# Will this change to a Trainium2 kernel pass its check?

The kernel runs 3 model parts in a row (opt350, modernb, gemma1b) on the 8 cores of one Trainium2 chip. It is written with Tile and Bass and kept as a source tree under src/, which a build step joins into one file. The check builds it, runs it in the instruction-level simulator with the race detector on, and compares the outputs with a reference. The source before the change passes.

## The change

~~~diff
--- a/src/gemma1b/layer.py
+++ b/src/gemma1b/layer.py
@@ -34,11 +34,10 @@
     g.w.update(cx.stream.run(plan.projections(cx, g, ("wq",)), after=[t.down_free], cond=cx.sp.pid == 0))
     values(cx, g, 1)
     g.w["wo"] = cx.stream.load(*plan.rows(cx, "w_o", g.wo[:]), after=[m.kv_used])
-EARLY, BEFORE_X2, BEHIND_X2 = (("wgate", 0, 6),), (("wgate", 6, 9), ("wup", 0, 9), ("wdown", 0, 2)), (("wdown", 2, 8),)
+EARLY, BEFORE_X2, REST, BEHIND_X2 = (("wgate", 0, 4),), (("wgate", 4, 9), ("wup", 0, 8)), (("wup", 8, 9),), (("wdown", 0, 8),)
 def mlp_weights(cx, g, m):
     plan.mlp_load(cx, g, EARLY, [m.up_free], cx.sp.pid == 0)
     plan.mlp_load(cx, g, (("wgate", 0, 9), ("wup", 0, 9)), [m.up_free], cx.sp.pid != 0)
-    plan.mlp_load(cx, g, (("wdown", 0, 2),), [m.picked], cx.sp.pid != 0)
 def small(cx, g):
     cache.clear_new(cx, g)
     g.weighted = factor_weights(cx, g)
@@ -61,7 +60,8 @@
         shifted = att.peak(cx, g, duo, full)
         mix = att.weigh(cx, g, r, duo, shifted, [value, *g.values])
         load_table(cx, Gelu)
-        plan.mlp_load(cx, g, BEHIND_X2, [project(cx, g, g.w, [mix])])
+        plan.mlp_load(cx, g, REST, [project(cx, g, g.w, [mix])], cx.sp.pid == 0)
+        plan.mlp_load(cx, g, BEHIND_X2, [])
         warm(cx, 12, cx.ring.peek(cx.pe))
 def feed(cx, g):
     with section(cx, "gemma1b_mlp"):
--- a/src/modernb/plan.py
+++ b/src/modernb/plan.py
@@ -58,8 +58,8 @@
     t.yT = m.place("m_yT", "act", 29152, [128, KT, OWN])
     m.expose(*t.kv, t.first, t.last, t.mine, t.y1)
     return t
-BATCHES = ((("wk", 0, 3),), (("wk", 3, 6), ("wv", 0, 6), ("wq", 0, 2)), (("wq", 2, 6), ("wgate", 0, 3)),
-           (("wgate", 3, 6), ("wup", 0, 6)), (("wo", 0, 6), ("wdown", 0, 9),))
+BATCHES = ((("wk", 0, 3),), (("wk", 3, 6), ("wv", 0, 6)), (("wq", 0, 6), ("wgate", 0, 3)), (("wup", 0, 6),),
+           (("wo", 0, 6), ("wgate", 3, 6), ("wdown", 0, 9)))
 def load(cx, t, batch, after=()):
     for name, lo, hi in BATCHES[batch]:
         src = cx.ins[f"modernb_w_{name[1:]}"][:, :].rearrange("(j p) n -> p j n", p=128)
~~~

## Review

The diff moves weight loads in src/gemma1b/layer.py between groups named EARLY, BEFORE_X2, REST and BEHIND_X2 and drops the wait on m.picked. This read around both hunks asks where BEFORE_X2 is used and which waits each mlp_load takes.

~~~text
$ cat -n src/gemma1b/layer.py | sed -n '1,80p'
1	from concourse import mybir
2	from src.common.section import section
3	from src.common.ahead import load_table, warm
4	from src.gemma1b import attention as att
5	from src.gemma1b import cache, plan
6	from src.gemma1b.finish import finish, residual
7	from src.gemma1b.heads import heads, new_value
8	from src.gemma1b.heads import project as project_tokens
9	from src.gemma1b.heads import weights as factor_weights
10	from src.gemma1b.mlp import down, hidden
11	from src.gemma1b.project import project
12	from src.modernb import plan as modernb_plan
13	Exp = mybir.ActivationFunctionType.Exp
14	Gelu = mybir.ActivationFunctionType.Gelu_apprx_tanh
15	def keys(cx, g, s, after):
16	    g.staged[s] = cx.stream.load(*plan.cache(cx, "k", s, g.kst[s][:]), after=after)
17	def values(cx, g, s, after=()):
18	    g.values.append(cx.stream.load(*plan.cache(cx, "v", s, g.v[:, s, 0:17, :]), after=after))
19	def turn_waiting(cx, g):
20	    cache.turn_keys(cx, g, cx.act, cx.dve)
21	def turn_norming(cx, g):
22	    for lanes in ((cx.act, cx.act), (cx.act, cx.act), (cx.act, cx.act), (cx.act,)):
23	        cache.turn_keys(cx, g, *lanes)
24	def key_weights(cx, g, m, t, sent):
25	    modernb_plan.load(cx, m, 3, [sent])
26	    g.w.update(cx.stream.run(plan.projections(cx, g, ("wk", "wv")), after=[t.up_free], cond=cx.sp.pid == 0))
27	def clear(cx, g, t):
28	    cache.clear_values(cx, g, [t.wo_free])
29	def first_values(cx, g):
30	    with section(cx, "gemma1b_values", apart=cx.lanes):
31	        values(cx, g, 0, g.keys_turned)
32	def attention_weights(cx, g, m, t, sent):
33	    modernb_plan.load(cx, m, 4, [sent])
34	    g.w.update(cx.stream.run(plan.projections(cx, g, ("wq",)), after=[t.down_free], cond=cx.sp.pid == 0))
35	    values(cx, g, 1)
36	    g.w["wo"] = cx.stream.load(*plan.rows(cx, "w_o", g.wo[:]), after=[m.kv_used])
37	EARLY, BEFORE_X2, BEHIND_X2 = (("wgate", 0, 6),), (("wgate", 6, 9), ("wup", 0, 9), ("wdown", 0, 2)), (("wdown", 2, 8),)
38	def mlp_weights(cx, g, m):
39	    plan.mlp_load(cx, g, EARLY, [m.up_free], cx.sp.pid == 0)
40	    plan.mlp_load(cx, g, (("wgate", 0, 9), ("wup", 0, 9)), [m.up_free], cx.sp.pid != 0)
41	    plan.mlp_load(cx, g, (("wdown", 0, 2),), [m.picked], cx.sp.pid != 0)
42	def small(cx, g):
43	    cache.clear_new(cx, g)
44	    g.weighted = factor_weights(cx, g)
45	    cache.gains(cx, g)
46	def tokens(cx, g, m):
47	    with section(cx, "gemma1b_tokens"):
48	        projected = project_tokens(cx, g, g.w, m.y1T, [m.picked])
49	        marks = heads(cx, g, m.y1T, projected)
50	        plan.mlp_load(cx, g, BEFORE_X2, [marks[0]], cx.sp.pid == 0)
51	def attention(cx, g):
52	    with section(cx, "gemma1b_attention"):
53	        load_table(cx, Exp)
54	        q = g.got[:, 0:16].rearrange("p (f h c) -> p f h c", f=2, h=4)
55	        k, v = (g.got[:, at:at + 4].rearrange("p (f c) -> p f c", f=2) for at in (16, 20))
56	        x = g.got[:, 24:36].rearrange("p (j c) -> p j c", j=6)
57	        cx.dve.tick(cx.dve.eng.tensor_copy(g.x[:, 0:6, :], x))
58	        cx.dve.tick(cx.dve.eng.tensor_copy(g.x[:, 6:9, :], x[:, 0:3, :]))
59	        r, duo, full = att.scores(cx, g, q, k, g.keys_turned)
60	        value = new_value(cx, g, v, [])
61	        shifted = att.peak(cx, g, duo, full)
62	        mix = att.weigh(cx, g, r, duo, shifted, [value, *g.values])
63	        load_table(cx, Gelu)
64	        plan.mlp_load(cx, g, BEHIND_X2, [project(cx, g, g.w, [mix])])
65	        warm(cx, 12, cx.ring.peek(cx.pe))
66	def feed(cx, g):
67	    with section(cx, "gemma1b_mlp"):
68	        down(cx, g, g.w, [hidden(cx, g, g.w)])
69	        cx.sp.see(g.w["wdown"])
70	def last(cx, g):
71	    with section(cx, "gemma1b_residual"):
72	        rest = residual(cx, g)
73	    with section(cx, "gemma1b_finish"):
74	        finish(cx, g, rest)
~~~

BEFORE_X2 is loaded at line 50 after marks[0], and BEHIND_X2 at line 64 after project; the wdown load of the other workers waited on m.picked at line 41. From plan.mlp_load in the diff: where do wgate, wup and wdown lie?

~~~text
$ cat -n src/gemma1b/plan.py | sed -n '1,80p'
1	from types import SimpleNamespace
2	from src.common.arena import F32
3	from src.gemma1b.config import BLK, D, E, HID, HID4, KT, OUT4, OWN, TOK
4	SMALL = 4608
5	def place(cx):
6	    m = cx.mem
7	    t = SimpleNamespace(w={}, turned_keys=0, keys_turned=[], staged={}, values=[])
8	    t.kT = m.place("g_kT", "east", 0, [128, OWN, 2, BLK, 128])
9	    t.kst = [m.place(f"g_kst{s}", "eastmid", 17408 + 8704 * s, [128, BLK, E]) for s in range(OWN)]
10	    t.v = m.place("g_v", "eastmid", 26112, [128, OWN, BLK + 1, E])
11	    t.wgate = m.place("g_wgate", "down", 0, [128, KT, HID])
12	    t.wup = m.place("g_wup", "down", 15552, [128, KT, HID])
13	    view = lambda lo, n: cx.up[:, lo:lo + KT * n].rearrange("p (j c) -> p j c", j=KT)
14	    t.wk, t.wv, t.wq = view(0, E), view(KT * E, E), view(2 * KT * E, 1024)
15	    t.wo = m.place("g_wo", "west", 0, [128, 8, D])
16	    t.wdown = m.place("g_wdown", "west", 27648, [108, 8, D])
17	    t.gain4 = m.place("g_gain4", "const", 2432, [128, OUT4])
18	    at = SMALL
19	    def small(name, shape, dtype=F32):
20	        nonlocal at
21	        size = (4 if dtype is F32 else 2)
22	        for n in shape[1:]:
23	            size *= n
24	        out = m.place(f"g_{name}", "act", at, shape, dtype)
25	        at += -(-size // 32) * 32
26	        return out
27	    bf = cx.ones.dtype
28	    t.pack = small("pack", [128, 8, 36], bf)
29	    t.got = small("got", [128, 36], bf)
30	    t.xq = small("xq", [128, KT, TOK], bf)
31	    t.xsq = small("xsq", [128, KT, TOK])
32	    t.xsum = small("xsum", [128, TOK])
33	    t.xsum6 = small("xsum6", [128, 6, TOK])
34	    t.part6 = small("part6", [128, 6, TOK])
35	    t.parts6 = small("parts6", [96, 3])
36	    t.ms6 = small("ms6", [96, 1])
37	    t.rstd6 = small("rstd6", [96, 1])
38	    t.diag6 = small("diag6", [96, 96])
39	    t.sq6 = small("sq6", [128, 6, 2, TOK])
40	    t.gain = small("gain", [128, 4, KT])
41	    t.gqk = small("gqk", [128, 5, 2])
42	    t.tail = small("tail", [1, 128], bf)
43	    t.x = small("x", [128, KT, OWN])
44	    t.xg1 = small("xg1", [128, KT, OWN])
45	    t.sq = small("sq", [128, KT, OWN])
46	    t.part2 = small("part2", [128, OWN], bf)
47	    t.ms2 = small("ms2", [128, OWN])
48	    t.rstd2 = small("rstd2", [128, OWN])
49	    t.vraw = small("vraw", [128, 2, TOK])
50	    t.qk = small("qk", [128, 5, 2, TOK])
51	    t.turn = small("turn", [128, 5, 2, TOK])
52	    t.turned = small("turned", [128, 5, 2, TOK])
53	    t.peak = small("peak", [128, 8])
54	    t.top = small("top", [8, 1])
55	    t.tops = small("tops", [8, OWN, BLK + 1, 4])
56	    t.pT = small("pT", [128, OWN, BLK + 1, 4], bf)
57	    t.sums = small("sums", [128, 8])
58	    t.rsum = small("rsum", [128, 8])
59	    t.mixT = small("mixT", [128, 8, OWN], bf)
60	    t.y = small("y", [128, KT, OWN])
61	    t.x2 = small("x2", [128, KT, OWN])
62	    t.x2all = small("x2all", [128, 8, KT, OWN])
63	    t.sq2 = small("sq2", [128, 8, KT, OWN])
64	    t.xg = small("xg", [128, KT, 32], bf)
65	    t.part4 = small("part4", [128, 32])
66	    t.high = small("high", [128, KT, 32], bf)
67	    t.low = small("low", [128, KT, 32], bf)
68	    t.ms4 = small("ms4", [128, 1])
69	    t.rstd4 = small("rstd4", [128, 1])
70	    t.sumsq = small("sumsq", [128, 1])
71	    t.gelu = small("gelu", [128, HID4], bf)
72	    t.hid = small("hid", [128, HID4], bf)
73	    t.hidT = small("hidT", [108, 2, 128], bf)
74	    t.part_out = small("part_out", [128, OUT4], bf)
75	    t.parts = small("parts", [128, D], bf)
76	    t.sum8 = small("sum8", [128, 32], bf)
77	    t.sum4 = small("sum4", [128, 32])
78	    t.squares = small("squares", [128, OUT4], bf)
79	    t.yg = small("yg", [128, OUT4])
80	    t.y2 = small("y2", [128, OUT4], bf)
~~~

g_wgate and g_wup lie in the region down at 0 and 15552, g_wdown in west at 27648, beside g_wo at 0; mlp_load is not in these lines. The rest of the same file: how does mlp_load turn its after list and cond into a load, and what does it record in g.w?

~~~text
$ cat -n src/gemma1b/plan.py | sed -n '81,140p'
81	    assert at <= 26176, at
82	    m.expose(t.pack, t.got, t.x2, t.x2all, t.part_out, t.parts, t.y2)
83	    return t
84	def cache(cx, name, s, tile):
85	    return (tile, cx.ins[f"gemma1b_{name}_past"][s, 0, :, :].rearrange("(p b) e -> p b e", b=BLK))
86	def rows(cx, name, tile):
87	    return (tile, cx.ins[f"gemma1b_{name}"][:, :].rearrange("(j p) n -> p j n", p=128))
88	def projections(cx, t, names):
89	    return {n: rows(cx, f"w_{n[1:]}", getattr(t, n)[:]) for n in names}
90	def load_gain(cx, t):
91	    for q in range(4):
92	        src = cx.ins["gemma1b_g_m2"][q * OUT4:(q + 1) * OUT4].unsqueeze(0).to_broadcast([32, OUT4])
93	        cx.sp.eng.dma_start(out=t.gain4[32 * q:32 * q + 32, :], in_=src).then_inc(cx.gain_sem, 16)
94	    t.gain_in = (cx.gain_sem, 64)
95	def mlp_load(cx, t, parts, after, cond=None):
96	    for name, lo, hi in parts:
97	        tile = getattr(t, name)
98	        src = cx.ins[f"gemma1b_w_{name[1:]}"][:, :].rearrange("(a p) n -> p a n", p=tile.shape[0])
99	        t.w[name] = t.w.get(name, []) + cx.stream.load(tile[:, lo:hi, :], src[:, lo:hi, :], after, cond)
100	        after = ()
~~~

g_wdown lies in the region west at 27648, and the third hunk of the diff changes the BATCHES that src/modernb/plan.py loads. This read of that file asks which m_ weights lie in west and down, at which offsets, and how load waits and records them.

~~~text
$ cat -n src/modernb/plan.py | sed -n '1,80p'
1	from types import SimpleNamespace
2	from src.common.arena import F32
3	from src.modernb.config import D, EDGE, FF, HALF, HT, KT, OWN, WIN
4	def place(cx):
5	    m = cx.mem
6	    t = SimpleNamespace(w={})
7	    t.wk = m.place("m_wk", "west", 0, [128, KT, D])
8	    t.wv = m.place("m_wv", "west", 9216, [128, KT, D])
9	    t.wq = m.place("m_wq", "west", 18432, [128, KT, D])
10	    t.wo = m.place("m_wo", "west", 27648, [128, KT, D])
11	    t.wdown = m.place("m_wdown", "west", 36864, [128, HT, D])
12	    t.wgate = m.place("m_wgate", "down", 0, [128, KT, FF])
13	    t.wup = m.place("m_wup", "down", 13824, [128, KT, FF])
14	    t.mask = m.place("m_mask", "const", 7488, [128, WIN])
15	    t.maskT = m.place("m_maskT", "const", 7840, [HALF, 2, OWN])
16	    t.sel = m.place("m_sel", "const", 8032, [12, KT, HALF])
17	    t.cosT = m.place("m_cosT", "const", 9088, [128, OWN], F32)
18	    t.sinT = m.place("m_sinT", "const", 9280, [128, OWN], F32)
19	    t.rot = m.place("m_rot", "const", 9472, [128, 128])
20	    t.sign = m.place("m_sign", "const", 9728, [128, 1], F32)
21	    t.kv = [m.place(f"m_kv{i}", "act", 17408 + 1280 * i, [128, 2 * KT, (EDGE, OWN, OWN, EDGE)[i]]) for i in range(4)]
22	    t.first = m.place("m_first", "act", 15360, [128, 2 * KT, EDGE])
23	    t.last = m.place("m_last", "act", 15872, [128, 2 * KT, EDGE])
24	    t.h = m.place("m_h", "act", 0, [96, D])
25	    t.hT = m.place("m_hT", "act", 1536, [128, KT, OWN])
26	    t.kb = m.place("m_kb", "act", 2112, [128, KT, OWN])
27	    t.k1 = m.place("m_k1", "act", 2688, [128, KT, OWN], F32)
28	    t.k2 = m.place("m_k2", "act", 3840, [128, KT, OWN], F32)
29	    t.qb = m.place("m_qb", "act", 4992, [128, KT, OWN])
30	    t.q1 = m.place("m_q1", "act", 5568, [128, KT, OWN], F32)
31	    t.q2 = m.place("m_q2", "act", 6720, [128, KT, OWN], F32)
32	    t.mine = m.place("m_mine", "act", 7936, [128, 2 * KT, OWN])
33	    t.qT = m.place("m_qT", "act", 9088, [128, KT, OWN])
34	    t.win = m.place("m_win", "act", 9728, [128, 2 * KT, WIN])
35	    t.turns = m.place("m_turns", "act", 34880, [16, 2, 3, 128])
36	    t.turnrows = m.place("m_turnrows", "act", 36416, [16, 2, 96])
37	    t.v = m.place("m_v", "act", 31 * 1024, [HALF, 2, 12, 65])
38	    t.pT = m.place("m_pT", "act", 22528, [HALF, 12 * 96 + 64])
39	    t.mix = m.place("m_mix", "act", 24960, [128, KT, 64])
40	    t.mixT = m.place("m_mixT", "act", 25728, [128, KT, OWN])
41	    t.neg = m.place("m_neg", "act", 14080, [128, KT], F32)
42	    t.shift = m.place("m_shift", "act", 14112, [128, KT, 2])
43	    t.aug = m.place("m_aug", "act", 27712, [12, 2, KT, OWN])
44	    t.rsum = m.place("m_rsum", "act", 14080, [128, KT], F32)
45	    t.xT = m.place("m_xT", "act", 26752, [128, KT, OWN])
46	    t.c = m.place("m_c", "act", 25216, [128, KT, OWN], F32)
47	    t.cg = m.place("m_cg", "act", 3840, [128, KT, OWN], F32)
48	    t.vb = m.place("m_vb", "act", 2112, [128, KT, OWN])
49	    t.sqb = m.place("m_sqb", "act", 2688, [128, KT, OWN])
50	    t.ms = m.place("m_ms", "act", 27328, [OWN, 1], F32)
51	    t.rstd = m.place("m_rstd", "act", 27360, [OWN, 1], F32)
52	    t.diag = m.place("m_diag", "act", 27392, [OWN, OWN], F32)
53	    t.h2T = m.place("m_h2T", "act", 28576, [128, KT, OWN])
54	    t.gelu = m.place("m_gelu", "act", 27712, [128, HT, OWN])
55	    t.hidT = m.place("m_hidT", "act", 0, [128, HT, OWN])
56	    t.y1 = m.place("m_y1", "act", 1024, [OWN, D])
57	    t.y1T = m.place("m_y1T", "act", 2560, [128, KT, 16])
58	    t.yT = m.place("m_yT", "act", 29152, [128, KT, OWN])
59	    m.expose(*t.kv, t.first, t.last, t.mine, t.y1)
60	    return t
61	BATCHES = ((("wk", 0, 3),), (("wk", 3, 6), ("wv", 0, 6), ("wq", 0, 2)), (("wq", 2, 6), ("wgate", 0, 3)),
62	           (("wgate", 3, 6), ("wup", 0, 6)), (("wo", 0, 6), ("wdown", 0, 9),))
63	def load(cx, t, batch, after=()):
64	    for name, lo, hi in BATCHES[batch]:
65	        src = cx.ins[f"modernb_w_{name[1:]}"][:, :].rearrange("(j p) n -> p j n", p=128)
66	        t.w[name] = t.w.get(name, []) + cx.stream.load(getattr(t, name)[:, lo:hi, :], src[:, lo:hi, :], after)
67	        after = ()
~~~

mlp_load hands after to the first part alone, and modernb load does too; m_wgate 3 to 6 now comes with batch 4, after m_wo. Which lines run stream.load, and where are m.up_free and m.picked set?

~~~text
$ grep -rnE 'key_weights|attention_weights|mlp_weights|modernb_plan|class Stream|stream\.|def load|up_free|down_free|\.picked|kv_used|wo_free|\.w\["(wgate|wup|wdown|wo|wq)"\]|w\["w' src
src/opt350/layer.py:15:    t.loaded = cx.stream.run(plan.qkv_loads(cx, t))
src/opt350/layer.py:16:    cx.stream.limit, cx.stream.size = FULL
src/opt350/layer.py:17:    t.w = cx.stream.run({**plan.small_loads(cx, t), **plan.out_load(cx, t), **plan.up_loads(cx, t, 0, 1)})
src/opt350/layer.py:19:    t.w.update(cx.stream.run({**plan.up_loads(cx, t, 1, 2), **plan.down_loads(cx, t, 0)}))
src/opt350/layer.py:42:        t.wo_free = marks[-1]
src/opt350/layer.py:57:        t.up_free = cx.pe.last()
src/opt350/layer.py:66:        t.down_free = down(cx, t, t.w, acc, t.hid_own)
src/opt350/project.py:23:    pe.see(w["wo"])
src/opt350/plan.py:59:def load_own(cx, t):
src/gemma1b/layer.py:12:from src.modernb import plan as modernb_plan
src/gemma1b/layer.py:16:    g.staged[s] = cx.stream.load(*plan.cache(cx, "k", s, g.kst[s][:]), after=after)
src/gemma1b/layer.py:18:    g.values.append(cx.stream.load(*plan.cache(cx, "v", s, g.v[:, s, 0:17, :]), after=after))
src/gemma1b/layer.py:24:def key_weights(cx, g, m, t, sent):
src/gemma1b/layer.py:25:    modernb_plan.load(cx, m, 3, [sent])
src/gemma1b/layer.py:26:    g.w.update(cx.stream.run(plan.projections(cx, g, ("wk", "wv")), after=[t.up_free], cond=cx.sp.pid == 0))
src/gemma1b/layer.py:28:    cache.clear_values(cx, g, [t.wo_free])
src/gemma1b/layer.py:32:def attention_weights(cx, g, m, t, sent):
src/gemma1b/layer.py:33:    modernb_plan.load(cx, m, 4, [sent])
src/gemma1b/layer.py:34:    g.w.update(cx.stream.run(plan.projections(cx, g, ("wq",)), after=[t.down_free], cond=cx.sp.pid == 0))
src/gemma1b/layer.py:36:    g.w["wo"] = cx.stream.load(*plan.rows(cx, "w_o", g.wo[:]), after=[m.kv_used])
src/gemma1b/layer.py:38:def mlp_weights(cx, g, m):
src/gemma1b/layer.py:39:    plan.mlp_load(cx, g, EARLY, [m.up_free], cx.sp.pid == 0)
src/gemma1b/layer.py:40:    plan.mlp_load(cx, g, (("wgate", 0, 9), ("wup", 0, 9)), [m.up_free], cx.sp.pid != 0)
src/gemma1b/layer.py:41:    plan.mlp_load(cx, g, (("wdown", 0, 2),), [m.picked], cx.sp.pid != 0)
src/gemma1b/layer.py:48:        projected = project_tokens(cx, g, g.w, m.y1T, [m.picked])
src/gemma1b/layer.py:69:        cx.sp.see(g.w["wdown"])
src/gemma1b/mlp.py:55:    pe.see(w["wdown"], *ready)
src/gemma1b/project.py:10:    pe.see(w["wo"], *ready)
src/gemma1b/plan.py:90:def load_gain(cx, t):
src/gemma1b/plan.py:99:        t.w[name] = t.w.get(name, []) + cx.stream.load(tile[:, lo:hi, :], src[:, lo:hi, :], after, cond)
src/modernb/layer.py:38:        m.kv_used = qkv.keys_values(cx, m, m.w, [mark], [])
src/modernb/layer.py:69:        m.up_free = cx.pe.last()
src/modernb/layer.py:70:        m.picked = mlp.down(cx, m, m.w, acc, hid)
src/modernb/mlp.py:32:            pe.see(w["wdown"], ready[m // 5])
src/modernb/mlp.py:41:    cx.act.see(t.picked)
src/modernb/project.py:12:        pe.see(w["wo"], mark)
src/modernb/plan.py:63:def load(cx, t, batch, after=()):
src/modernb/plan.py:66:        t.w[name] = t.w.get(name, []) + cx.stream.load(getattr(t, name)[:, lo:hi, :], src[:, lo:hi, :], after)
src/modernb/bands.py:5:def load_turns(cx, t):
src/modernb/qkv.py:25:    k = project(cx, t.wk, t.hT, duo[:, 0:N], [w["wk"], *ready])
(54 lines in all)
~~~

m.up_free is set at src/modernb/layer.py:69 and m.picked at line 70, but the list stopped short of the stream and the callers. Which file sets cx.stream and its run and load, and which lines call key_weights, attention_weights, mlp_weights and tokens of src/gemma1b/layer.py?

~~~text
$ grep -rnE 'stream =|def run\(self|def load\(self|def see\(|def peek\(|key_weights|attention_weights|mlp_weights|first_values|tokens\(|turn_norming|modernb_plan\.load|SLOTS|place\("[a-z0-9_]+", "(down|west)"|view\(|cx\.up\b' src
src/opt350/plan.py:14:    cx.up = m.place("up", "up", 0, [128, 16 * K])
src/opt350/plan.py:15:    t.wup = cx.up[:, 0:8 * K].rearrange("p (j c) -> p j c", j=KT)
src/opt350/plan.py:16:    t.wdown = cx.up[:, 8 * K:16 * K].rearrange("p (j c) -> p j c", j=HT)
src/gemma1b/layer.py:21:def turn_norming(cx, g):
src/gemma1b/layer.py:24:def key_weights(cx, g, m, t, sent):
src/gemma1b/layer.py:25:    modernb_plan.load(cx, m, 3, [sent])
src/gemma1b/layer.py:29:def first_values(cx, g):
src/gemma1b/layer.py:32:def attention_weights(cx, g, m, t, sent):
src/gemma1b/layer.py:33:    modernb_plan.load(cx, m, 4, [sent])
src/gemma1b/layer.py:38:def mlp_weights(cx, g, m):
src/gemma1b/layer.py:46:def tokens(cx, g, m):
src/gemma1b/layer.py:48:        projected = project_tokens(cx, g, g.w, m.y1T, [m.picked])
src/gemma1b/mlp.py:8:def tokens(tile):
src/gemma1b/mlp.py:13:    return dve.tick(dve.eng.tensor_tensor(tokens(t.xg), t.x2all[:], gain, ALU.mult))
src/gemma1b/plan.py:11:    t.wgate = m.place("g_wgate", "down", 0, [128, KT, HID])
src/gemma1b/plan.py:12:    t.wup = m.place("g_wup", "down", 15552, [128, KT, HID])
src/gemma1b/plan.py:13:    view = lambda lo, n: cx.up[:, lo:lo + KT * n].rearrange("p (j c) -> p j c", j=KT)
src/gemma1b/plan.py:14:    t.wk, t.wv, t.wq = view(0, E), view(KT * E, E), view(2 * KT * E, 1024)
src/gemma1b/plan.py:15:    t.wo = m.place("g_wo", "west", 0, [128, 8, D])
src/gemma1b/plan.py:16:    t.wdown = m.place("g_wdown", "west", 27648, [108, 8, D])
src/gemma1b/finish.py:8:    high = dve.do(dve.eng.tensor_copy(tokens(t.high), t.x2all[:]))
src/gemma1b/finish.py:9:    low = dve.tick(dve.eng.tensor_tensor(tokens(t.low), t.x2all[:], tokens(t.high), ALU.subtract))
src/modernb/plan.py:7:    t.wk = m.place("m_wk", "west", 0, [128, KT, D])
src/modernb/plan.py:8:    t.wv = m.place("m_wv", "west", 9216, [128, KT, D])
src/modernb/plan.py:9:    t.wq = m.place("m_wq", "west", 18432, [128, KT, D])
src/modernb/plan.py:10:    t.wo = m.place("m_wo", "west", 27648, [128, KT, D])
src/modernb/plan.py:11:    t.wdown = m.place("m_wdown", "west", 36864, [128, HT, D])
src/modernb/plan.py:12:    t.wgate = m.place("m_wgate", "down", 0, [128, KT, FF])
src/modernb/plan.py:13:    t.wup = m.place("m_wup", "down", 13824, [128, KT, FF])
src/schedule.py:56:        opt.down_own(cx, t, lambda sent: gemma.key_weights(cx, g, m, t, sent), lambda: gemma.turn_waiting(cx, g),
src/schedule.py:57:                     lambda: gemma.turn_norming(cx, g))
src/schedule.py:58:        gemma.first_values(cx, g)
src/schedule.py:60:    modernb.queries(cx, m, lambda sent: gemma.attention_weights(cx, g, m, t, sent))
src/schedule.py:65:        modernb.feed(cx, m, acc, lambda: gemma.small(cx, g), lambda: gemma.mlp_weights(cx, g, m))
src/schedule.py:66:        gemma.tokens(cx, g, m)
src/common/core.py:18:        self.stream = Stream(tc, self.sp)
src/common/stream.py:15:    def load(self, dst, src, after=(), cond=None):
src/common/stream.py:41:    def run(self, loads, after=(), cond=None):
src/common/lanes.py:13:    def see(self, *marks):
src/common/rings.py:12:    def peek(self, pe):
~~~

The callers stand in src/schedule.py lines 56 to 66, load of the stream at src/common/stream.py:15, and the region down holds g_ and m_ wgate and wup. How does Stream.load space its DMAs, count its semaphores and take waits, in particular with cond?

~~~text
$ cat -n src/common/stream.py | sed -n '1,60p'
1	RING = 16
2	FULL = (14 << 18, 14 << 16)
3	START = (6 << 18, 1 << 19)
4	RUN = 8192
5	def cuts(n, parts):
6	    at = [n * i // parts for i in range(parts + 1)]
7	    return list(zip(at, at[1:]))
8	class Stream:
9	    def __init__(self, tc, lane):
10	        self.lane = lane
11	        self.ring = [tc.alloc_semaphore(f"stream{i}") for i in range(RING)]
12	        self.count = 0
13	        self.flying = []
14	        self.limit, self.size = START
15	    def load(self, dst, src, after=(), cond=None):
16	        self.lane.see(*after)
17	        if dst.shape[0] > 16 and dst.shape[0] % 16:
18	            even = dst.shape[0] - dst.shape[0] % 16
19	            return [mark for cut in (slice(0, even), slice(even, dst.shape[0])) for mark in self.load(dst[cut], src[cut], (), cond)]
20	        if len(dst.shape) == 2:
21	            return [self.piece(dst, src, 2 * dst.shape[0] * dst.shape[1], cond)]
22	        rows, tiles, width = dst.shape
23	        marks = []
24	        for left, right in cuts(width, -(-2 * width // RUN)):
25	            size = 2 * rows * tiles * (right - left)
26	            for lo, hi in cuts(tiles, min(-(-size // self.size), tiles)):
27	                piece = (dst[:, lo:hi, left:right], src[:, lo:hi, left:right])
28	                marks.append(self.piece(*piece, size * (hi - lo) // tiles, cond))
29	        return marks
30	    def piece(self, dst, src, size, cond=None):
31	        turn, slot = divmod(self.count, RING)
32	        sem = self.ring[slot]
33	        while self.flying and (len(self.flying) >= RING or sum(n for _, n in self.flying) + size > self.limit):
34	            mark, _ = self.flying.pop(0)
35	            self.lane.see(mark)
36	        self.lane.eng.dma_start(out=dst, in_=src, cond=cond, max_dma_last_dim=RUN).then_inc(sem, 16)
37	        self.count += 1
38	        mark = (sem, 16 * (turn + 1))
39	        self.flying.append((mark, size))
40	        return mark
41	    def run(self, loads, after=(), cond=None):
42	        return {name: self.load(dst, src, after, cond) for name, (dst, src) in loads.items()}
~~~

From the callers at src/schedule.py:56 to 66: in which program order do batches 3 and 4, the modernb feed and the attention section run?

~~~text
$ cat -n src/schedule.py | sed -n '20,82p'
20	    nc = tc.nc
21	    cx = Core(tc, ins, outs)
22	    cx.side = Side(cx.duos[3])
23	    cx.stat = cx.mem.place("stat", "const", 7168, [128, 64], F32)
24	    place_consts(cx)
25	    t, m, g = opt_plan.place(cx), modernb_plan.place(cx), gemma_plan.place(cx)
26	    y0_in, y0_slots = gathered(cx, "y0_in", 96, 1024)
27	    y1_in, y1_slots = gathered(cx, "y1_in", 48, 768)
28	    acc = cx.duos[3]
29	    flat = lambda x: x[:, :, :].rearrange("p a c -> p (a c)")
30	    with exchange.alltoall(cx, t.heads[:], t.mixT[:], "R p (S c) -> S p R c"):
31	        with section(cx, "opt350_heads"):
32	            opt.begin(cx, t)
33	            modernb.begin(cx, m)
34	            gemma_plan.load_gain(cx, g)
35	            build_consts32(cx)
36	            opt.heads(cx, t)
37	    tokens = [[flat(t.x1P[:, d, 4 * h:4 * h + 4, :]) for d in range(3)] for h in (0, 1)]
38	    with exchange.four(cx, tokens[0] + tokens[1]) as peers:
39	        modernb.constants(cx, m, lambda: opt.open_project(cx, t), lambda spare: opt.spread_gains(cx, t, spare), lambda sent: (
40	            t.w.update(cx.stream.run(opt_plan.down_loads(cx, t, 1), [sent])), modernb.weights(cx, m, 1, [])))
41	        opt.project(cx, t)
42	        for h in (0, 1):
43	            peers.send(tokens[h], [flat(t.x1T[:, 4 * h:4 * h + 4, :])] * 3, h == 1)
44	    with exchange.four(cx, [flat(x) for half in t.part_in for x in half]) as peers:
45	        opt.up_own(cx, t, lambda sent: (gemma.keys(cx, g, 0, [sent, t.east_free]), gemma.keys(cx, g, 1, [t.wo_free]),
46	                                        modernb.weights(cx, m, 2, [])))
47	        opt.peers(cx, t, lambda: gemma.clear(cx, g, t))
48	        peers.send([flat(x) for x in t.part_in[0]], [flat(x) for x in t.part_out[0]], False)
49	        opt.peers_rest(cx, t)
50	        peers.send([flat(x) for x in t.part_in[1]], [flat(x) for x in t.part_out[1]], True)
51	        modernb.slots(cx, m)
52	    pieces = lambda x: [flat(x[:, 6 * h:6 * h + 6, :]) for h in (0, 1)]
53	    links = {-2: ([flat(m.kv[0])], [flat(m.last)]), -1: (pieces(m.kv[1]), pieces(m.mine)),
54	             1: (pieces(m.kv[2]), pieces(m.mine)), 2: ([flat(m.kv[3])], [flat(m.first)])}
55	    with exchange.neighbours(cx, links):
56	        opt.down_own(cx, t, lambda sent: gemma.key_weights(cx, g, m, t, sent), lambda: gemma.turn_waiting(cx, g),
57	                     lambda: gemma.turn_norming(cx, g))
58	        gemma.first_values(cx, g)
59	        modernb.keys(cx, m, t.y0, t.y0_marks, lambda: opt.rest(cx, t))
60	    modernb.queries(cx, m, lambda sent: gemma.attention_weights(cx, g, m, t, sent))
61	    with exchange.to_zero(cx, y0_slots, [t.y0[:]], long=True):
62	        modernb.windows(cx, m, acc)
63	    modernb.attention(cx, m, acc)
64	    with exchange.from_zero(cx, g.got[:], [g.pack[:, r, :] for r in range(8)]):
65	        modernb.feed(cx, m, acc, lambda: gemma.small(cx, g), lambda: gemma.mlp_weights(cx, g, m))
66	        gemma.tokens(cx, g, m)
67	    with exchange.to_zero(cx, y1_slots, [m.y1[:]], long=True):
68	        modernb.out(cx, m, acc)
69	    x2 = g.x2[:].rearrange("p j c -> p (j c)")
70	    with exchange.gather(cx, g.x2all[:].rearrange("p r j c -> p r (j c)"), x2, "R p c -> S p R c"):
71	        gemma.attention(cx, g)
72	    quarter = [slice(288 * q, 288 * q + 288) for q in range(4)]
73	    with exchange.to_zero(cx, [[g.parts[16 * r:16 * r + 16, cut] for cut in quarter] for r in range(1, 8)],
74	                          [g.part_out[32 * q:32 * q + 16, :] for q in range(4)], last=True):
75	        gemma.feed(cx, g)
76	    store(cx, outs[0], t.y0, y0_in, 96)
77	    store(cx, outs[1], m.y1, y1_in, 48)
78	    gemma.last(cx, g)
79	    for q, cut in enumerate(quarter):
80	        (nc.sync, nc.scalar)[q % 2].dma_start(out=outs[2][:, cut], in_=g.y2[32 * q:32 * q + 16, :])
~~~

load emits lane.see before any piece and cond reaches the DMA alone, so the wait on project precedes BEHIND_X2 on every core. Open hazards: weights read before arrival, g_wdown over m_wo and m_wdown, SP's dropped m.picked wait. From src/modernb/mlp.py:32, which marks guard the wgate, wup and wdown reads?

~~~text
$ cat -n src/modernb/mlp.py | sed -n '1,60p'
1	from concourse import mybir
2	from src.common.matmul import standing
3	from src.modernb.config import HT, KT, OWN
4	from src.modernb.project import N
5	ALU = mybir.AluOpType
6	Gelu = mybir.ActivationFunctionType.Gelu_apprx_tanh
7	GROUPS = ((0, 5), (5, 9))
8	def gate_up(cx, t, w, ready):
9	    pe, act, dve, ring = cx.pe, cx.act, cx.dve, cx.ring
10	    pe.see(*ready)
11	    marks = []
12	    for lo, hi in GROUPS:
13	        r, duo = ring.take(pe)
14	        n = (hi - lo) * OWN
15	        full = []
16	        for b, name in ((0, "wgate"), (1, "wup")):
17	            pe.see(w[name])
18	            full.append(standing(cx, duo[:, b * 512:], getattr(t, name), t.h2T, hi - lo, OWN, first=lo))
19	        act.see(full[0])
20	        gelu = t.gelu[:, lo:hi, :].rearrange("p m c -> p (m c)")
21	        g = act.tick(act.eng.activation(gelu, duo[:, 0:n], Gelu))
22	        dve.see(full[1], g)
23	        hid = t.hidT[:, lo:hi, :].rearrange("p m c -> p (m c)")
24	        mark = dve.tick(dve.eng.tensor_tensor(hid, duo[:, 512:512 + n], gelu, ALU.mult))
25	        ring.give(r, g, mark)
26	        marks.append(mark)
27	    return marks
28	def down(cx, t, w, acc, ready):
29	    pe, dve = cx.pe, cx.dve
30	    for m in range(HT):
31	        if m in (0, 5):
32	            pe.see(w["wdown"], ready[m // 5])
33	        for c in range(KT):
34	            last = pe.eng.matmul(acc[:, c * OWN:(c + 1) * OWN], lhsT=t.wdown[:, m, c * 128:(c + 1) * 128],
35	                                 rhs=t.hidT[:, m, :], start=False, stop=m == HT - 1 and c == KT - 1, skip_group_check=True)
36	    full = pe.tick(last)
37	    y = acc[:, 0:N].rearrange("p (j c) -> p j c", j=KT)
38	    dve.see(full)
39	    return dve.tick(dve.eng.tensor_copy(t.y1T[:], y[:, :, 1:32:2]))
40	def keep(cx, t, acc):
41	    cx.act.see(t.picked)
42	    return cx.act.tick(cx.act.eng.copy(t.yT[:], acc[:, 0:N].rearrange("p (j c) -> p j c", j=KT)))
43	def turn_out(cx, t, ready):
44	    pe, dve, ring = cx.pe, cx.dve, cx.ring
45	    pe.see(*ready)
46	    r, duo = ring.take(pe)
47	    for j in range(KT):
48	        bank = (j >= 3) * 512 + (j % 3) * 128
49	        last = pe.eng.matmul(duo[0:OWN, bank:bank + 128], lhsT=t.yT[:, j, :], rhs=cx.ident[:], start=j % 3 == 0, stop=j % 3 == 2)
50	    dve.see(pe.tick(last))
51	    src = duo[0:OWN, :].rearrange("p (b c) -> p b c", b=2)[:, :, 0:384]
52	    mark = dve.tick(dve.eng.tensor_copy(t.y1[:].rearrange("p (b c) -> p b c", b=2), src))
53	    ring.give(r, mark)
~~~

gate_up sees the whole lists of wgate and wup at line 17 and down that of wdown at line 32, so later arrival is covered in modernb. src/gemma1b/mlp.py:55 sees wdown of the gemma1b part: which marks guard g_wgate and g_wup, now that slot 8 of g_wup comes after project on core 0?

~~~text
$ cat -n src/gemma1b/mlp.py | sed -n '8,68p'
8	def tokens(tile):
9	    return tile[:, :, 0:TOK].rearrange("p j (r c) -> p r j c", r=8)
10	def scaled(cx, t):
11	    dve = cx.dve
12	    gain = t.gain[:, 2, :].unsqueeze(1).unsqueeze(3).to_broadcast([128, 8, KT, OWN])
13	    return dve.tick(dve.eng.tensor_tensor(tokens(t.xg), t.x2all[:], gain, ALU.mult))
14	def factor(cx, t, cell, left, right, *ready):
15	    pe, dve, pool = cx.pe, cx.dve, cx.pool
16	    pe.see(*ready)
17	    for _, rows in QUARTERS:
18	        last = pe.eng.matmul(cell[rows, :], lhsT=left, rhs=right, start=True, stop=True)
19	    dve.see(pe.tick(last))
20	    pool.see(dve.tick(dve.eng.tensor_scalar(t.ms4[:], cell, 1.0 / D, EPS, op0=ALU.mult, op1=ALU.add)))
21	    return pool.tick(pool.eng.tensor_tensor(t.rstd4[:], t.ms4[:], cx.mhalf[:, 0:1], ALU.pow))
22	def hidden(cx, t, w):
23	    pe, act, dve, ring = cx.pe, cx.act, cx.dve, cx.ring
24	    pe.see(scaled(cx, t))
25	    mark = sum_squares(cx, t.x2all[:], t.sq2[:], t.sq2[:].rearrange("p r j c -> p r c j"),
26	                       t.part4[:, 0:TOK].rearrange("p (r c) -> p r c", r=8), [])
27	    r, duo = ring.take(pe)
28	    s, side = ring.take(pe)
29	    full = []
30	    for b, name in ((0, "wgate"), (1, "wup")):
31	        pe.see(w[name])
32	        for j in range(KT):
33	            for q, rows in QUARTERS:
34	                last = pe.eng.matmul(duo[rows, b * 512:b * 512 + HID4], lhsT=t.xg[:, j, :],
35	                                     rhs=getattr(t, name)[:, j, q * HID4:(q + 1) * HID4], start=j == 0, stop=j == KT - 1)
36	            if b == 0 and j == 3:
37	                rstd = factor(cx, t, side[:, 0:1], t.part4[:], cx.ones32[:, 0:1], mark)
38	        full.append(pe.tick(last))
39	    act.see(rstd, full[0])
40	    gelu = act.tick(act.eng.activation(t.gelu[:], duo[:, 0:HID4], Gelu, scale=t.rstd4[:, 0:1]))
41	    dve.see(rstd, full[1], gelu)
42	    hid = dve.tick(dve.eng.scalar_tensor_tensor(t.hid[:], duo[:, 512:512 + HID4], t.rstd4[:, 0:1], t.gelu[:], op0=ALU.mult,
43	                                                op1=ALU.mult))
44	    ring.give(r, gelu, hid)
45	    pe.see(hid)
46	    bank = as_bf16(side)[0:HID4 // 2, 1024:1024 + 256]
47	    for c in (0, 1):
48	        last = pe.eng.transpose(bank[:, c * 128:(c + 1) * 128], t.hid[:, c * 108:(c + 1) * 108], cx.ident[:])
49	    act.see(pe.tick(last))
50	    mark = act.tick(act.eng.copy(t.hidT[:].rearrange("p c q -> p (c q)"), bank))
51	    ring.give(s, mark)
52	    return mark
53	def down(cx, t, w, ready):
54	    pe, dve, ring = cx.pe, cx.dve, cx.ring
55	    pe.see(w["wdown"], *ready)
56	    r, duo = ring.take(pe)
57	    for a in range(8):
58	        for q, rows in QUARTERS:
59	            last = pe.eng.matmul(duo[rows, 0:OUT4], lhsT=t.hidT[:, a % 2, 32 * (a // 2):32 * (a // 2) + 32],
60	                                 rhs=t.wdown[:, a, q * OUT4:(q + 1) * OUT4], start=a == 0, stop=a == 7)
61	    dve.see(pe.tick(last))
62	    mark = dve.tick(dve.eng.tensor_copy(t.part_out[:], duo[:, 0:OUT4]))
63	    ring.give(r, mark)
64	    return mark
~~~

src/schedule.py:60 to 68 calls queries and feed with the load callbacks, and m.up_free and m.picked are set at src/modernb/layer.py:69 and 70: does each load callback run before its readers?

~~~text
$ cat -n src/modernb/layer.py | sed -n '26,88p'
26	        then(r)
27	def slots(cx, m):
28	    with section(cx, "modernb_slots"):
29	        bands.clear_slots(cx, m)
30	def weights(cx, m, batch, after):
31	    plan.load(cx, m, batch, after)
32	def keys(cx, m, y0, ready, meanwhile):
33	    with section(cx, "modernb_keys"):
34	        r, duo = cx.ring.take(cx.pe)
35	        mark = enter(cx, m, y0, ready, duo)
36	        cx.ring.give(r, mark, m.xT_mark)
37	        meanwhile()
38	        m.kv_used = qkv.keys_values(cx, m, m.w, [mark], [])
39	def queries(cx, m, loads):
40	    with section(cx, "modernb_queries", by_lanes=[m.qT]):
41	        m.q_mark = qkv.queries(cx, m, m.w)
42	        loads(m.q_used)
43	def windows(cx, m, acc):
44	    with section(cx, "modernb_windows", by_lanes=[m.win, m.pT]):
45	        m.pad = cx.pool.tick(cx.pool.eng.memset(m.pT[:, 1152:1216], 0.0))
46	        m.opened = scores.open_scores(cx, m, [])
47	        open_sum(cx, m, acc, [])
48	        window.cut(cx, cx.act, m, 6, 6, [0])
49	        keys = [window.cut(cx, cx.dve, m, 0, 6, [0, 2, 3]), window.cut(cx, cx.act, m, 0, 6, [1, 4])]
50	        m.kv_free = [keys, window.cut(cx, cx.act, m, 6, 6, [1, 2, 3, 4])]
51	def attention(cx, m, acc):
52	    with section(cx, "modernb_attention"):
53	        scores.close_scores(cx, m, m.opened, [m.kv_free[0], m.q_mark])
54	        scores.lower(cx, m)
55	        v = []
56	        probs = open_probs(cx, m, lambda: v.append(window.values(cx, m, 0, acc, [m.kv_free[1]])))
57	        aug = scores.shift(cx, m, acc, v)
58	        r, duo = cx.ring.take(cx.pe)
59	        v.append(window.values(cx, m, 1, duo, []))
60	        cx.ring.give(r, v[1])
61	        p = close_probs(cx, m, probs, aug)
62	        load_table(cx, Gelu)
63	        m.heads_free = add_heads(cx, m, m.w, acc, mix(cx, m, [*p, *v, m.pad]))
64	        m.h2_mark = second_norm(cx, m, acc, m.heads_free)
65	def feed(cx, m, acc, first, loads):
66	    with section(cx, "modernb_mlp"):
67	        first()
68	        hid = mlp.gate_up(cx, m, m.w, [m.h2_mark])
69	        m.up_free = cx.pe.last()
70	        m.picked = mlp.down(cx, m, m.w, acc, hid)
71	        loads()
72	def out(cx, m, acc):
73	    with section(cx, "modernb_out"):
74	        mlp.turn_out(cx, m, [mlp.keep(cx, m, acc)])
~~~

hidden and down see whole lists at lines 31 and 55; feed of modernb calls loads after setting both marks. Open: the wq guard of src/modernb/qkv.py:queries, the mark that project of src/gemma1b/project.py returns, and whether see of src/common/lanes.py waits. What do lines naming these show?

~~~text
$ grep -rnE 'wait_ge|wait_op|def (see|tick|last|queries|project)\(|w\["w|t\.wo\[|t\.wq|t\.x2\[|self\.(seen|known|met)\b|return pe\.tick|^def residual' src
src/opt350/mix.py:15:    return pe.tick(last)
src/opt350/layer.py:38:def project(cx, t):
src/opt350/project.py:20:    return pe.tick(last)
src/opt350/project.py:23:    pe.see(w["wo"])
src/opt350/project.py:28:            last = pe.eng.matmul(acc[0:OWN, cut], lhsT=t.heads[:, s, :], rhs=t.wo[:, s, cut], start=False, stop=s == KT - 1)
src/opt350/plan.py:10:    t.wq = m.place("o_wq", "east", 24 * K, [128, KT, 128])
src/opt350/plan.py:65:    return {"wo": (t.wo[:], cx.ins["opt350_w_o"][:, :].rearrange("(j p) n -> p j n", p=128))}
src/opt350/ffn.py:44:    return pe.tick(last)
src/opt350/ffn.py:70:    return pe.tick(last)
src/gemma1b/layer.py:36:    g.w["wo"] = cx.stream.load(*plan.rows(cx, "w_o", g.wo[:]), after=[m.kv_used])
src/gemma1b/layer.py:69:        cx.sp.see(g.w["wdown"])
src/gemma1b/layer.py:70:def last(cx, g):
src/gemma1b/mlp.py:55:    pe.see(w["wdown"], *ready)
src/gemma1b/project.py:8:def project(cx, t, w, ready):
src/gemma1b/project.py:10:    pe.see(w["wo"], *ready)
src/gemma1b/project.py:23:    mark = dve.tick(dve.eng.tensor_tensor(t.x2[:], t.y[:], t.x[:], ALU.add))
src/gemma1b/plan.py:14:    t.wk, t.wv, t.wq = view(0, E), view(KT * E, E), view(2 * KT * E, 1024)
src/gemma1b/finish.py:6:def residual(cx, t):
src/gemma1b/attention.py:35:    return pe.tick(pe.eng.matmul(duo[:, 0:N], lhsT=cx.ones32[0:8, :], rhs=rhs, start=False, stop=True, skip_group_check=True))
src/gemma1b/heads.py:15:def project(cx, t, w, y1T, ready):
src/modernb/layer.py:39:def queries(cx, m, loads):
src/modernb/mlp.py:32:            pe.see(w["wdown"], ready[m // 5])
src/modernb/project.py:12:        pe.see(w["wo"], mark)
src/modernb/project.py:15:                last = pe.eng.matmul(acc[:, i * OWN:(i + 1) * OWN], lhsT=t.wo[:, j, i * 128:(i + 1) * 128], rhs=t.mixT[:, j],
src/modernb/project.py:17:    return pe.tick(last)
src/modernb/plan.py:9:    t.wq = m.place("m_wq", "west", 18432, [128, KT, D])
src/modernb/qkv.py:6:def project(cx, w, hT, bank, ready):
src/modernb/qkv.py:25:    k = project(cx, t.wk, t.hT, duo[:, 0:N], [w["wk"], *ready])
src/modernb/qkv.py:27:    pe.see(w["wv"])
src/modernb/qkv.py:41:def queries(cx, t, w):
src/modernb/qkv.py:44:    q = project(cx, t.wq, t.hT, duo[:, 0:N], [w["wq"]])
src/common/turn.py:16:    return pe.tick(last)
src/common/section.py:9:        self.closer.eng.wait_ge(*self.closer.last()).then_inc(self.cx.fin, 1)
src/common/colnorm.py:10:    return pe.tick(last)
src/common/colnorm.py:17:    return pe.tick(last)
src/common/colnorm.py:25:    return pe.tick(pe.eng.matmul(wide, lhsT=cx.ones32[0:n, :], rhs=t.diag[0:n, 0:n], start=True, stop=True))
src/common/lanes.py:6:        self.seen = {}
src/common/lanes.py:7:    def tick(self, inst):
src/common/lanes.py:11:    def last(self):
src/common/lanes.py:13:    def see(self, *marks):
(44 lines in all)
~~~

The lines show the wq guard (src/modernb/qkv.py:44) and the DVE tick on g.x2 (src/gemma1b/project.py:23); the return of project and the body of see in src/common/lanes.py were not shown. Do the simulator and race detector accept g_wdown loaded behind the wait on project?

## Verdict

1. The change shifts m_wq 0:2 and m_wgate 3:6 to later batches, g_wgate 4:6 and g_wup 8:9 to later loads, and g_wdown 0:2 behind project. The slices remain complete.
2. Early reads: src/modernb/qkv.py:44 and src/modernb/mlp.py:17 and 32 see whole mark lists; batches 2 and 4 are issued before these readers (src/schedule.py:46, 60, 65). src/gemma1b/mlp.py:31 and 55 do likewise. Closed.
3. g_wgate and g_wup overlie m_wgate and m_wup in down. Both first loads still see m.up_free, set after gate_up (src/modernb/layer.py:69). Closed as far as last() marks the final matmul, likely.
4. g_wdown (west from 27648) overlies m_wo and m_wdown. Formerly m.picked or marks[0] ordered slots 0:2. Now BEHIND_X2 has an empty list, which weighs most. Stream.load calls lane.see outside cond (src/common/stream.py:16, 36), so SP waits on project on every core before those DMAs. project follows the modernb reads and m.picked through tokens (src/gemma1b/layer.py:48). The return of project is likely the DVE mark of its line 23; that and the body of see stay unread.
5. Ring semaphores: piece sees the earlier flight before reusing a slot (stream.py:33-35), whatever the piece count. Closed.
6. Deadlock: REST waits on project, ahead of hidden; the old line 64 waited there too. SP work in the exchanges was not read; weighed as small.

Forecast: passes.

## The check

~~~text
tile_stack_opt350_modernb_gemma1b.py: 49 modules, 2257 lines
Relative error of output 0 in the simulator: 3.932e-03
Relative error of output 1 in the simulator: 6.187e-03
Relative error of output 2 in the simulator: 8.826e-03
1 passed
~~~

## What the pass rests on

The changed kernel passed, with errors up to 8.826e-03. BEHIND_X2 passes an empty list; src/common/lanes.py:13 named see but its body was not shown. Does see emit every wait at once, or skip marks already seen?

~~~text
$ cat -n src/common/lanes.py | sed -n '1,40p'
1	class Lane:
2	    def __init__(self, tc, engine, name):
3	        self.eng = engine
4	        self.sem = tc.alloc_semaphore(name)
5	        self.n = 0
6	        self.seen = {}
7	    def tick(self, inst):
8	        inst.then_inc(self.sem, 1)
9	        self.n += 1
10	        return (self.sem, self.n)
11	    def last(self):
12	        return (self.sem, self.n)
13	    def see(self, *marks):
14	        for mark in marks:
15	            if isinstance(mark, list):
16	                self.see(*mark)
17	                continue
18	            sem, count = mark
19	            if count > self.seen.get(sem.num, 0):
20	                self.eng.wait_ge(sem, count)
21	                self.seen[sem.num] = count
22	    def do(self, inst):
23	        mark = self.tick(inst)
24	        self.see(mark)
25	        return mark
~~~

BEFORE_X2 at src/gemma1b/layer.py:50 makes SP see marks[0] on every core, perhaps a second guard of g_wdown besides project. project_tokens takes m.picked at line 48. From heads and project in src/gemma1b/heads.py: does marks[0] follow m.picked?

~~~text
$ cat -n src/gemma1b/heads.py | sed -n '1,70p'
1	from concourse import mybir
2	from src.common.consts import column
3	from src.common.matmul import standing
4	from src.gemma1b.config import BLK, D, E, EPS, KT, OWN, TOK
5	ALU = mybir.AluOpType
6	X = mybir.AxisListType.X
7	Square = mybir.ActivationFunctionType.Square
8	N = 6 * TOK
9	def weights(cx, t):
10	    pool = cx.pool
11	    for i, (v, qk) in enumerate(((0.0, 1.0 / E), (1.0 / D, EPS / D), (EPS, EPS * EPS))):
12	        pool.do(pool.eng.memset(t.parts6[0:N, i:i + 1], qk))
13	        pool.do(pool.eng.memset(t.parts6[0:TOK, i:i + 1], v))
14	    return pool.last()
15	def project(cx, t, w, y1T, ready):
16	    pe, dve, ring = cx.pe, cx.dve, cx.ring
17	    dve.see(t.weighted, *ready)
18	    gain = lambda lo, hi: t.gain[:, 0, lo:hi].unsqueeze(2).to_broadcast([128, hi - lo, TOK])
19	    dve.tick(dve.eng.tensor_tensor(t.xq[:, 0:6, :], y1T[:], gain(0, 6), ALU.mult))
20	    pe.see(dve.tick(dve.eng.tensor_tensor(t.xq[:, 6:9, :], y1T[:, 0:3, :], gain(6, 9), ALU.mult)))
21	    r, duo = ring.take(pe)
22	    col = 0
23	    for name, tiles in (("wv", 2), ("wq", 8), ("wk", 2)):
24	        pe.see(w[name])
25	        full = standing(cx, duo[:, col:], getattr(t, name), t.xq, tiles, TOK)
26	        col += tiles * TOK
27	    dve.tick(dve.eng.tensor_tensor(t.xsq[:, 0:6, :], y1T[:], y1T[:], ALU.mult))
28	    dve.do(dve.eng.tensor_tensor(t.xsq[:, 6:9, :], y1T[:, 0:3, :], y1T[:, 0:3, :], ALU.mult))
29	    dve.do(dve.eng.tensor_reduce(t.xsum[:], t.xsq[:].rearrange("p j c -> p c j"), X, ALU.add))
30	    summed = dve.tick(dve.eng.tensor_copy(t.xsum6[:], t.xsum[:].unsqueeze(1).to_broadcast([128, 6, TOK])))
31	    return r, duo, full, summed
32	def heads(cx, t, y1T, projected):
33	    pe, act, dve, pool, ring = cx.pe, cx.act, cx.dve, cx.pool, cx.ring
34	    r, duo, full, summed = projected
35	    raw = duo[:, 0:2 * N].rearrange("p (h f c) -> p h f c", h=6, f=2)
36	    act.see(full)
37	    squared = act.tick(act.eng.activation(t.sq6[:], raw, Square))
38	    by_core = lambda x: x.rearrange("p a (r c) -> p a r c", r=8)
39	    x = t.pack[:, :, 24:36].rearrange("p r (j c) -> p j r c", j=6)
40	    read = act.tick(act.eng.copy(t.vraw[:], raw[:, 0]))
41	    copied = act.tick(act.eng.copy(x, by_core(y1T[:])))
42	    s, cells = ring.take(pe)
43	    pe.see(summed)
44	    dve.see(pe.tick(pe.eng.matmul(cells[0:N, 0:1], lhsT=t.xsum6[:].rearrange("p h c -> p (h c)"), rhs=cx.ones32[:, 0:1],
45	                                  start=True, stop=True)))
46	    dve.tick(dve.eng.tensor_scalar(t.ms6[:], cells[0:N, 0:1], t.parts6[0:N, 1:2], t.parts6[0:N, 2:3], op0=ALU.mult, op1=ALU.add))
47	    dve.see(squared)
48	    part = dve.tick(dve.eng.tensor_reduce(t.part6[:], t.sq6[:].rearrange("p h f c -> p h c f"), X, ALU.add))
49	    dve.see(read)
50	    qk = raw[:, 1:6]
51	    gain = t.gqk[:].unsqueeze(3).to_broadcast([128, 5, 2, TOK])
52	    dve.do(dve.eng.tensor_tensor(t.qk[:], qk, gain, ALU.mult))
53	    pe.see(part)
54	    sums = pe.tick(pe.eng.matmul(cells[0:N, 512:513], lhsT=t.part6[:].rearrange("p h c -> p (h c)"), rhs=cx.ones32[:, 0:1],
55	                                 start=True, stop=True))
56	    dve.see(sums)
57	    pool.see(dve.tick(dve.eng.tensor_scalar(t.ms6[:], cells[0:N, 512:513], t.parts6[0:N, 0:1], t.ms6[:], op0=ALU.mult, op1=ALU.add)))
58	    factor = pool.tick(pool.eng.tensor_tensor(t.rstd6[:], t.ms6[:], cx.mhalf[0:N, 0:1], ALU.pow))
59	    dve.do(dve.eng.tensor_scalar_mul(t.turn[:], t.qk[:], column(cx, "gemma1b_sin")))
60	    cos = column(cx, "gemma1b_cos")
61	    dve.tick(dve.eng.scalar_tensor_tensor(t.turned[:, :, 0, :], t.qk[:, :, 0, :], cos, t.turn[:, :, 1, :],
62	                                          op0=ALU.mult, op1=ALU.subtract))
63	    dve.tick(dve.eng.scalar_tensor_tensor(t.turned[:, :, 1, :], t.qk[:, :, 1, :], cos, t.turn[:, :, 0, :],
64	                                          op0=ALU.mult, op1=ALU.add))
65	    dve.see(factor)
66	    pe.see(dve.tick(dve.eng.tensor_scalar_mul(t.diag6[:], cx.ident32[0:N, 0:N], t.rstd6[:, 0:1])))
67	    dve.see(pe.tick(pe.eng.matmul(cells[:, 0:N], lhsT=cx.ones32[0:N, :], rhs=t.diag6[:], start=True, stop=True)))
68	    wide = by_core(cells[:, 0:N].rearrange("p (h c) -> p h c", h=6))
69	    for f in (0, 1):
70	        out = t.pack[:, :, 8 * f:8 * f + 8].rearrange("p r (h c) -> p h r c", h=4)
~~~

src/common/section.py:9 waits on the last mark of a closer and increments cx.fin, which could add an order between sections beside the marks. Does a section also hold SP back at its start or end, so that a load without its mark would still be ordered?

~~~text
$ cat -n src/common/section.py | sed -n '1,50p'
1	from contextlib import contextmanager
2	def names_in(instructions):
3	    aps = [getattr(a, "bass_ap", None) for i in instructions for a in (*i.ins, *i.outs)]
4	    return {ap.tensor.name for ap in aps if ap is not None}
5	class Open:
6	    def __init__(self, cx, closer):
7	        self.cx, self.closer, self.done, self.count = cx, closer, {}, 0
8	    def close(self, tensors):
9	        self.closer.eng.wait_ge(*self.closer.last()).then_inc(self.cx.fin, 1)
10	        self.count += 1
11	        return self.set(self.count, tensors)
12	    def set(self, count, tensors):
13	        self.done[(self.cx.fin, count)] = [t[:] for t in tensors]
14	        return count
15	    def free(self, marks, *tensors):
16	        self.closer.see(*marks)
17	        self.close(tensors)
18	@contextmanager
19	def section(cx, name, closer=None, by_lanes=(), apart=()):
20	    nc, closer = cx.nc, closer or cx.pool
21	    cx.in_order()
22	    before = {i.name for i in nc.all_instructions()}
23	    state = Open(cx, closer)
24	    with cx.tc.tile_critical(name=name, done=state.done):
25	        entered = state.close([])
26	        yield state
27	        for lane in cx.lanes:
28	            if lane is not closer and lane.n and lane not in apart:
29	                closer.see(lane.last())
30	        seen = names_in(i for i in nc.all_instructions() if i.name not in before)
31	        early = {ap.tensor.name for aps in state.done.values() for ap in aps}
32	        late = [t for t in cx.mem.tensors() if t.name in seen - early]
33	        private = {t.name for t in late if cx.mem.private(t)} | {t.name for t in by_lanes}
34	        state.set(entered, [t for t in late if t.name in private])
35	        state.close([t for t in late if t.name not in private])
36	    cx.in_order()
~~~

see drops a wait already taken; marks[0] stems from DVE work after its wait on m.picked (src/gemma1b/heads.py:17), and in a section the closer waits on its own last mark and on those of other lanes not in apart, with no SP wait shown. Does a listing of lib show whether the race detector judges by order or by simulated time?

~~~text
$ grep -rnE 'RaceCondition|race_detect|vector.?clock|happens.before|potentially conflicting' lib/concourse
(library or docs, not printed)
~~~

The listing does not show whether order or simulated time decides. Does the check report a race if SP loads g_wdown before the wait on marks[0], and so before project too?

BEHIND_X2 names no wait; the earlier waits on marks[0] and project both follow m.picked, the end of modernb down. The patch moves that one load to the end of mlp_weights, where SP has waited on m.up_free but on no mark of down. The DMAs into west from 27648 then reach slots of m_wdown, from 36864, that PE matmuls of src/modernb/mlp.py:34 read with no order between them, which should be a data race.

~~~diff
--- a/src/gemma1b/layer.py
+++ b/src/gemma1b/layer.py
@@ -38,6 +38,7 @@
 def mlp_weights(cx, g, m):
     plan.mlp_load(cx, g, EARLY, [m.up_free], cx.sp.pid == 0)
     plan.mlp_load(cx, g, (("wgate", 0, 9), ("wup", 0, 9)), [m.up_free], cx.sp.pid != 0)
+    plan.mlp_load(cx, g, BEHIND_X2, [])
 def small(cx, g):
     cache.clear_new(cx, g)
     g.weighted = factor_weights(cx, g)
@@ -61,7 +62,6 @@
         mix = att.weigh(cx, g, r, duo, shifted, [value, *g.values])
         load_table(cx, Gelu)
         plan.mlp_load(cx, g, REST, [project(cx, g, g.w, [mix])], cx.sp.pid == 0)
-        plan.mlp_load(cx, g, BEHIND_X2, [])
         warm(cx, 12, cx.ring.peek(cx.pe))
 def feed(cx, g):
     with section(cx, "gemma1b_mlp"):
~~~

The race detector should stop the run with a RaceCondition between the SP DMA into g_wdown and a PE matmul reading m_wdown; the build likely succeeds, and a bad read is the second possibility.

~~~text
tile_stack_opt350_modernb_gemma1b.py: 49 modules, 2257 lines
E   concourse.bass_interp.WorkerRaceCondition: Worker process crashed during simulation: 1 (exit code 1), 3 (exit code 1), 4 (exit code 1), 5 (exit code 1), 6 (exit code 1), 7 (exit code 1), 8 (exit code 1)
E   Worker 1 raised bass_rust.RaceCondition: Single-core race (core 0)
E   WRITE(timed_kernel/g_wdown_209) without proper synchronization with prior op READ(timed_kernel/m_wdown_151) which is PE instruction #1094, but this WRITE is only synchronized with PE instructions through #1093. The current op is SDMA packets on HWDGE queue of SP (qSPDynamicHW) engines 0,1,2,3,4,5,6,7,8,9,10,11,12,13,14,15 (#72 on engine 0).
E   Prior Instruction I-8937 :  PE Matmult wait:S[dve]>=125 out=[dt.float32@duo3_set:[[1024, 128], [1, 48]]] in=[dt.bfloat16@timed_kernel/m_hidT_198_set:[[432, 128], [1, 48]], dt.bfloat16@timed_kernel/m_wdown_151_set:[[6912, 128], [1, 128]]] start_tensor_calc=False stop_tensor_calc=False tile_size=(128, 128) tile_position=(0, 0)  layer=timed_kernel
E   Current Instruction I-9013 :  SP DMACopy wait:S[stream10]>=64 out=[dt.bfloat16@timed_kernel/g_wdown_209_set+4608:[[9216, 96], [1152, 4], [1, 1152]]] in=[dt.bfloat16@gemma1b_w_down_set+497664:[[1152, 96], [124416, 4], [1, 1152]]] queue=qSPDynamicHW mode=Copy oob_is_err=True cce_op=AluOpType.bypass single_packet=False ant_dge_precooked=True  update:S[stream14]+=16 layer=timed_kernel
E   Prior READ AP: PhysicalAccessPattern(ap=[[6912, 128], [1, 128]], offset=0, dtype=dt.bfloat16, dynamic_ap_info=None, memref='timed_kernel/m_wdown_151', memsetref='timed_kernel/m_wdown_151_set', shape_register=None, bass_ap=None)
E   Current WRITE AP: PhysicalAccessPattern(ap=[[9216, 96], [1152, 4], [1, 1152]], offset=4608, dtype=dt.bfloat16, dynamic_ap_info=None, memref='timed_kernel/g_wdown_209', memsetref='timed_kernel/g_wdown_209_set', shape_register=None, bass_ap=None)
E   Shadow view of prior READ:1693
E   Shadow view of current WRITE:1849
E   Prior Instruction Traceback:
E     File "test_sim_stack_opt350_modernb_gemma1b.py", line 1161, in test_tile_stack_opt350_modernb_gemma1b
E       _rtest()
E     File "test_sim_stack_opt350_modernb_gemma1b.py", line 867, in test_tile_stack_opt350_modernb_gemma1b
E       _ret = tile_stack_opt350_modernb_gemma1b_kernel(tc, ins, outs)
E     File "src/main.py:8, in tile_stack_opt350_modernb_gemma1b_kernel
E       schedule__run(tc, ins, outs)
E     File "src/schedule.py:65, in schedule__run
E       modernb_layer__feed(cx, m, acc, lambda: gemma1b_layer__small(cx, g), lambda: gemma1b_layer__mlp_weights(cx, g, m))
E     File "src/modernb/layer.py:70, in modernb_layer__feed
E       m.picked = modernb_mlp__down(cx, m, m.w, acc, hid)
E     File "src/modernb/mlp.py:34, in modernb_mlp__down
E       last = pe.eng.matmul(acc[:, c * modernb_config__OWN:(c + 1) * modernb_config__OWN], lhsT=t.wdown[:, m, c * 128:(c + 1) * 128],
E   Current Instruction Traceback:
E     File "test_sim_stack_opt350_modernb_gemma1b.py", line 1161, in test_tile_stack_opt350_modernb_gemma1b
E       _rtest()
E     File "test_sim_stack_opt350_modernb_gemma1b.py", line 867, in test_tile_stack_opt350_modernb_gemma1b
E       _ret = tile_stack_opt350_modernb_gemma1b_kernel(tc, ins, outs)
E     File "src/main.py:8, in tile_stack_opt350_modernb_gemma1b_kernel
E       schedule__run(tc, ins, outs)
E     File "src/schedule.py:65, in schedule__run
E       modernb_layer__feed(cx, m, acc, lambda: gemma1b_layer__small(cx, g), lambda: gemma1b_layer__mlp_weights(cx, g, m))
E     File "src/modernb/layer.py:71, in modernb_layer__feed
E       loads()
E     File "src/schedule.py:65, in <lambda>
E       modernb_layer__feed(cx, m, acc, lambda: gemma1b_layer__small(cx, g), lambda: gemma1b_layer__mlp_weights(cx, g, m))
E     File "src/gemma1b/layer.py:41, in gemma1b_layer__mlp_weights
E       gemma1b_plan__mlp_load(cx, g, gemma1b_layer__BEHIND_X2, [])
E     File "src/gemma1b/plan.py:99, in gemma1b_plan__mlp_load
E       t.w[name] = t.w.get(name, []) + cx.stream.load(tile[:, lo:hi, :], src[:, lo:hi, :], after, cond)
E     File "src/common/stream.py:19, in load
...
E     File "src/common/stream.py:36, in piece
E       self.lane.eng.dma_start(out=dst, in_=src, cond=cond, max_dma_last_dim=common_stream__RUN).then_inc(sem, 16)
E   caused by RuntimeError: in instruction I-9013: OpDebugInfo(OpDebugInfoData { op_name: None, tensorizer_id: None, filename: Some("tile_stack_opt350_modernb_gemma1b.py"), lineno: Some(250), bass_funcname: Some("common_stream__Stream.piece"), kernel_name: Some("test_tile_stack_opt350_modernb_gemma1b:timed_kernel"), 
E   (The other workers' errors are in this exception's `raised`, and on stderr.)
1 failed
~~~

## Why

g_wdown starts at 27648 in west and overlaps m_wdown, placed from 36864. In the passing version BEHIND_X2 carries an empty list, but on SP its DMAs stand behind the waits on marks[0] and project, which Stream.load takes outside cond. In project_tokens DVE waits on m.picked before the later DVE work from which both marks likely come. With the load moved into mlp_weights, behind m.up_free, worker 1 raised RaceCondition: the g_wdown write was synchronized with PE only through #1093, while the m_wdown read in down was #1094. The move left both waits and the later sections behind, so the runs isolate none of them.

In this kernel, the g_wdown slots over m_wdown held when SP loaded them after its waits on marks[0] and project, and raced with modernb's down when loaded behind m.up_free without a wait on m.picked or either of those marks.

Read before the verdict: src/gemma1b/layer.py:1-80, src/gemma1b/plan.py:1-80, src/gemma1b/plan.py:81-140, src/modernb/plan.py:1-80, src/common/stream.py:1-60, src/schedule.py:20-82, src/modernb/mlp.py:1-60, src/gemma1b/mlp.py:8-68, src/modernb/layer.py:26-88.
